# Will this change to a Trainium2 kernel pass its check?

The kernel runs 3 model parts in a row (gpt2xl, stablelm, starcoder3) on the 8 cores of one Trainium2 chip. It is written with Tile and Bass and kept as a source tree under src/, which a build step joins into one file. The check builds it, runs it in the instruction-level simulator with the race detector on, and compares the outputs with a reference. The source before the change passes.

## The change

~~~diff
--- a/src/common/consts.py
+++ b/src/common/consts.py
@@ -36,5 +36,7 @@
     nc.gpsimd.memset(stage, 1.0)
     nc.gpsimd.affine_select(stage, stage, [[-16, 8], [-1, 16]], ALU.is_equal, 0.0, base=0, channel_multiplier=1)
     nc.vector.memset(m.pick, 0.0)
-    nc.vector.tensor_reduce(m.pick[:, 32:48], stage.rearrange("p r a -> p a r"), mybir.AxisListType.X, ALU.max)
+    nc.vector.tensor_reduce(m.pick[:, 48:64], stage.rearrange("p r a -> p a r"), mybir.AxisListType.X, ALU.max)
+def rows_of(m, first, n):
+    return m.pick[:, 48 - first:48 - first + n]
 
--- a/src/common/norm.py
+++ b/src/common/norm.py
@@ -16,10 +16,10 @@
     s.last(m.dve, st, mv)
     return mark
 def scales(m, s, mv, eps, mark):
-    g, n = m.nc.gpsimd, mv.shape[0]
+    g, lo, n = m.nc.gpsimd, mv.start_partition(), mv.shape[0]
     m.pool.wait(mark)
     m.pool.wait(m.pool.tick(g.tensor_scalar(mv[:, 1:2], mv[:, 1:2], eps, None, ALU.add)))
-    m.pool.wait(m.pool.tick(g.tensor_tensor(mv[:, 2:3], mv[:, 1:2], m.minus_half[0:n, :], ALU.pow)))
+    m.pool.wait(m.pool.tick(g.tensor_tensor(mv[:, 2:3], mv[:, 1:2], m.minus_half[lo:lo + n, :], ALU.pow)))
     mark = m.pool.tick(g.tensor_scalar(mv[:, 3:4], mv[:, 0:1], mv[:, 2:3], -1.0, ALU.mult, ALU.mult))
     s.last(m.pool, mv, m.minus_half)
     return mark
--- a/src/common/tables.py
+++ b/src/common/tables.py
@@ -7,12 +7,12 @@
     m.ones = p("ones", "K", 768, [128, 128])
     m.cols1 = p("cols1", "K", 1024, [128, 64], F32)
     m.cols2 = p("cols2", "K", 1280, [128, 80], F32)
-    m.pick = p("pick", "K", 1600, [128, 80])
+    m.pick = p("pick", "K", 4032, [128, 112])
     m.minus_half = p("minus_half", "K", 1792, [128, 1], F32)
     m.warm = p("warm", "K", 2304, [128, 1], F32)
-    m.stage2 = p("stage2", "K", 4032, [80, 128])
+    m.stage2 = p("stage2", "H", 768, [80, 128])
     m.silu_free = [(), ()]
-    m.y0all = [m.nc.dram_tensor(f"y0all{h}", [8, 48, 1600], BF16)[:, :, :] for h in range(2)]
+    m.y0all = [m.nc.dram_tensor(f"y0all{n}", [8, rows, 1600], BF16)[:, :, :] for n, rows in enumerate((32, 64))]
     m.y1all = m.nc.dram_tensor("y1all", [8, 32, 2048], BF16)[:, :, :]
     m.y2all = m.nc.dram_tensor("y2all", [24, 3072], BF16)[:, :]
 
--- a/src/gpt2xl/config.py
+++ b/src/gpt2xl/config.py
@@ -6,7 +6,9 @@
 FF = 800
 FT = 7
 CHUNKS = [(n * 400, 400) for n in range(4)]
-HALVES = [(0, 48), (64, 112)]
+ROWS = 96
+def place(b):
+    return (b - 2) % 6
 def krows(k):
     return min(128, D - 128 * k)
 def frows(f):
--- a/src/gpt2xl/down.py
+++ b/src/gpt2xl/down.py
@@ -1,7 +1,7 @@
 from src.common import flip
 from src.gpt2xl import config as c
 def run(m, s, b, banks):
-    nc, at, hid = m.nc, 128 * (b % 3), m.hid[b // 3]
+    nc, at, hid = m.nc, 128 * (c.place(b) % 3), m.hid[c.place(b) // 3]
     for n, (a, size) in enumerate(c.CHUNKS):
         m.pe.wait(*banks[n].freed)
         for f in range(6):
--- a/src/gpt2xl/exchanges.py
+++ b/src/gpt2xl/exchanges.py
@@ -1,20 +1,22 @@
 from src.gpt2xl import config as c
 def scatter_mix(m, x, half):
-    lo, hi = c.HALVES[half]
-    x.scatter(m.mixown[lo:hi, :, :], m.mix[half][:, :, 0:192], "R (S a) i f -> S (i a) R f")
-    x.scatter(m.mix24[lo:hi, :, :], m.mix[half][:, :, 192:256], "R (S a) i f -> S (i a) R f")
+    for blocks in ((0, 2), (2, 3)) if not half else ((0, 3),):
+        lo = 16 * c.place(3 * half + blocks[0])
+        hi = lo + 16 * (blocks[1] - blocks[0])
+        src = m.mix[half][:, blocks[0]:blocks[1], :]
+        x.scatter(m.mixown[lo:hi, :, :], src[:, :, 0:192], "R (S a) i f -> S (i a) R f")
+        x.scatter(m.mix24[lo:hi, :, :], src[:, :, 192:256], "R (S a) i f -> S (i a) R f")
 def gather_h2(m, x):
     for h in range(2):
-        x.gather(m.h2T[h].rearrange("p r k t -> p r (k t)"), m.h2own[h].rearrange("p k t -> p (k t)"), "R p f -> S p R f")
+        x.gather(m.h2T[h].rearrange("p r k t -> p r (k t)"), m.h2own[:, h].rearrange("p k t -> p (k t)"), "R p f -> S p R f")
 def scatter_part(m, x, b):
     x.scatter(m.recv[b], m.part[b], "R (S a) n -> S (R a) n")
-def send_y0(m, x, half):
-    lo, hi = c.HALVES[half]
-    x.to_rank0(m.y0all[half], lambda rank: m.y0all[half][rank, :, :], m.y0[lo:hi, :])
-    m.nc.sync.dma_start(m.y0all[half][0, :, :], m.y0[lo:hi, :])
-def store_y0(m, half):
-    for i in range(3):
-        at = 384 * half + 128 * i
-        m.nc.sync.dma_start(m.outs[0][at:at + 128, :].rearrange("(r a) n -> r a n", r=8), m.y0all[half][:, 16 * i:16 * i + 16, :],
-                            cond=m.pid == 0)
+def send_y0(m, x, n):
+    lo, hi = ((64, 96), (0, 64))[n]
+    x.to_rank0(m.y0all[n], lambda rank: m.y0all[n][rank, :, :], m.y0[lo:hi, :])
+    m.nc.sync.dma_start(m.y0all[n][0, :, :], m.y0[lo:hi, :])
+def store_y0(m, n):
+    for i, b in enumerate(((0, 1), (2, 3, 4, 5))[n]):
+        m.nc.sync.dma_start(m.outs[0][128 * b:128 * b + 128, :].rearrange("(r a) n -> r a n", r=8),
+                            m.y0all[n][:, 16 * i:16 * i + 16, :], cond=m.pid == 0, max_dma_last_dim=1600)
 
--- a/src/gpt2xl/finish.py
+++ b/src/gpt2xl/finish.py
@@ -1,18 +1,19 @@
 from concourse import mybir
 from src.common import gemm
+from src.common.consts import rows_of
 from src.gpt2xl import config as c
 ALU = mybir.AluOpType
-def run(m, s, half, banks, chunks, after=None):
-    lo, hi = c.HALVES[half]
-    for n, (a, size) in enumerate(chunks):
-        bank = banks[n % len(banks)]
-        ps = bank.f32[lo:hi, 0:size]
-        pairs = [(m.pick[:, 32 - 16 * i:80 - 16 * i], m.recv[3 * half + i][:, a:a + size]) for i in range(3)]
+def run(m, s, blocks, banks, chunks, after=None):
+    lo, n = 16 * c.place(blocks[0]), 16 * len(blocks)
+    for i, (a, size) in enumerate(chunks):
+        bank = banks[i % len(banks)]
+        ps = bank.f32[lo:lo + n, 0:size]
+        pairs = [(rows_of(m, 16 * j, n), m.recv[b][:, a:a + size]) for j, b in enumerate(blocks)]
         m.dve.wait(gemm.chain(m, s, ps, bank, pairs))
-        mark = m.dve.tick(m.nc.vector.tensor_tensor(m.y0[lo:hi, a:a + size], ps, m.xres[lo:hi, a:a + size], ALU.add))
+        mark = m.dve.tick(m.nc.vector.tensor_tensor(m.y0[lo:lo + n, a:a + size], ps, m.xres[lo:lo + n, a:a + size], ALU.add))
         bank.freed = (mark,)
         s.last(m.dve, bank.f32, m.xres, m.y0)
         if after:
-            mark = after(n, a, size, mark)
+            mark = after(i, a, size, mark)
     return mark
 
--- a/src/gpt2xl/loads.py
+++ b/src/gpt2xl/loads.py
@@ -16,9 +16,9 @@
 def owned(m, s):
     parts = []
     for b in range(c.BLOCKS):
-        lo = 16 * (b % 3) + 64 * (b // 3)
+        lo = 16 * c.place(b)
         parts.append((m.xown[lo:lo + 16, :], m.ins["gpt2xl_x"][bass.ds(m.pid * 16 + 128 * b, 16), :]))
-    return m.stream.load(s, m.xown, parts), m.stream.load(s, m.rowb, [(m.rowb, m.ins["gpt2xl_b_o"][None, :].partition_broadcast(112))])
+    return m.stream.load(s, m.xown, parts), m.stream.load(s, m.rowb, [(m.rowb, m.ins["gpt2xl_b_o"][None, :].partition_broadcast(96))])
 def bias_down(m, s):
-    return m.stream.load(s, m.rowd, [(m.rowd, m.ins["gpt2xl_b_down"][None, :].partition_broadcast(112))])
+    return m.stream.load(s, m.rowd, [(m.rowd, m.ins["gpt2xl_b_down"][None, :].partition_broadcast(96))])
 
--- a/src/gpt2xl/norm2.py
+++ b/src/gpt2xl/norm2.py
@@ -5,20 +5,18 @@
 ALU = mybir.AluOpType
 CUT = 900
 def run(m, s, stats_mark, banks):
-    st, mv = m.st[0][0:112, :, :], m.mv[0][0:112, :]
+    st, mv = m.st[0][0:c.ROWS, :, :], m.mv[0][0:c.ROWS, :]
     mark = norm.aggregate(m, s, st, mv, 4, stats_mark)
     mark = norm.scales(m, s, mv, c.EPS, mark)
     ready = [norm.centred(m, s, line, m.xhat2[:, a:b], m.xres[:, a:b], mv, mark)
              for line, a, b in ((m.dve, 0, CUT), (m.act, CUT, c.D))]
     m.pool.wait(mark)
-    pad = [m.pool.tick(m.nc.gpsimd.memset(t[64:128, 12, :], 0.0)) for t in m.h2own]
-    s.last(m.pool, *m.h2own)
-    tiles = [(128 * k, c.krows(k)) for k in range(c.KT)]
+    pad = m.pool.tick(m.nc.gpsimd.memset(m.h2own[64:128, :, 12, :], 0.0))
+    s.last(m.pool, m.h2own)
     gains, biases = columns(m, 30, 43)
-    for h, (lo, hi) in enumerate(c.HALVES):
-        ps = flip.transposes(m, s, m.xhat2[lo:hi, :], tiles, banks[2 * h:2 * h + 2], 9, *ready)
-        dst = lambda k, t=m.h2own[h]: t[0:c.krows(k), k, :]
-        flip.scaled(m, s, ps, dst, gains, biases, *pad)
+    ps = flip.transposes(m, s, m.xhat2, [(128 * k, c.krows(k)) for k in range(c.KT)], banks, 9, *ready)
+    ps = [(t.rearrange("p (h t) -> p h t", h=2), mark, bank) for t, mark, bank in ps]
+    flip.scaled(m, s, ps, lambda k: m.h2own[0:c.krows(k), :, k, :], gains, biases, pad)
     return ready
 def with_bias(m, s, loaded, ready):
     m.pool.settle()
--- a/src/gpt2xl/plan.py
+++ b/src/gpt2xl/plan.py
@@ -10,26 +10,26 @@
     m.xhat = [p(f"centred{i}", "F", 3072 + 3200 * i, [128, c.D]) for i in range(3)]
     m.PT = [p(f"PT{i}", "F", 7680 + 4608 * i, [128, 6, c.HALF]) for i in range(2)]
     m.mix = [p(f"mix{h}", "F", 16896 + 1536 * h, [128, 3, 256]) for h in range(2)]
-    m.mixown = p("mixown", "F", 0, [112, 8, 192])
-    m.mix24 = p("mix24", "F", 3072, [112, 8, 64])
-    m.mixT = p("mixT", "F", 4096, [128, c.KT, 112])
-    m.xhat2 = p("xhat2", "F", 7680, [112, c.D])
-    m.h2own = [p(f"h2own{h}", "F", 10880 + 1248 * h, [128, c.KT, 48]) for h in range(2)]
+    m.mixown = p("mixown", "F", 0, [96, 8, 192])
+    m.mix24 = p("mix24", "F", 3072, [96, 8, 64])
+    m.mixT = p("mixT", "F", 4096, [128, c.KT, 96])
+    m.xhat2 = p("xhat2", "F", 7680, [96, c.D])
+    m.h2own = p("h2own", "F", 10880, [128, 2, c.KT, 48])
     m.part = [p(f"part{b}", "F", 3200 * b, [128, c.D]) for b in range(c.BLOCKS)]
     m.QT = [p(f"QT{h}", "G", 3072 * h, [128, c.SLOTS, c.HALF]) for h in range(2)]
     m.KTr = [p(f"KTr{h}", "G", 6144 + 3072 * h, [128, c.SLOTS, c.HALF]) for h in range(2)]
     m.V = p("V", "G", 12288, [128, c.BLOCKS, c.SLOTS, 65])
     m.hid = [p(f"hid{h}", "G", 5376 * h, [128, c.FT, c.HALF]) for h in range(2)]
-    m.y0 = p("y0own", "G", 10752, [112, c.D])
-    m.xres = p("xres", "H", 0, [112, c.D], F32)
+    m.y0 = p("y0own", "G", 10752, [96, c.D])
+    m.xres = p("xres", "H", 0, [96, c.D], F32)
     m.wo = p("wo", "A", 0, [128, c.KT, c.D])
     m.wup = p("wup", "B", 0, [128, c.KT, c.FF])
     m.wdn = p("wdn", "B", 20800, [128, 6, c.D])
     m.wdn6 = p("wdn6", "B", 40000, [128, 400])
     m.wup6 = p("wup6", "F", 13408, [128, c.KT, 128])
-    m.xown = p("xown", "D", 0, [112, c.D])
-    m.rowb = p("rowb", "D", 3200, [112, c.D])
-    m.rowd = p("rowd", "G", 10752, [112, c.D])
+    m.xown = p("xown", "D", 0, [96, c.D])
+    m.rowb = p("rowb", "D", 3200, [96, c.D])
+    m.rowd = p("rowd", "G", 10752, [96, c.D])
     m.stage1 = p("stage1", "H", 0, [26, 128])
     m.stage1b = p("stage1b", "H", 256, [4, 128])
     m.stage1c = p("stage1c", "H", 512, [33, 128])
--- a/src/gpt2xl/project.py
+++ b/src/gpt2xl/project.py
@@ -3,17 +3,12 @@
 from src.gpt2xl import config as c
 ALU = mybir.AluOpType
 def residual(m, s, free, loaded):
-    g = m.nc.gpsimd
     m.pool.settle()
-    m.pool.wait(free)
-    m.pool.wait(m.pool.tick(g.memset(m.xres[32:64, :], 0.0)), *loaded)
-    for lo, hi in c.HALVES:
-        m.pool.settle()
-        mark = m.pool.tick(g.tensor_tensor(m.xres[lo:hi, :], m.xown[lo:hi, :], m.rowb[lo:hi, :], ALU.add))
+    m.pool.wait(free, *loaded)
+    m.pool.tick(m.nc.gpsimd.tensor_tensor(m.xres, m.xown, m.rowb, ALU.add))
     s.last(m.pool, m.xres, m.xown, m.rowb)
-    return mark
 def turned(m, s, banks):
-    nc, n = m.nc, 112
+    nc, n = m.nc, c.ROWS
     pad = m.pool.tick(nc.gpsimd.memset(m.mixT[64:128, 12, :], 0.0))
     s.last(m.pool, m.mixT)
     flat = m.mixown.rearrange("p r f -> p (r f)")
@@ -29,14 +24,14 @@
     nc = m.nc
     for n, (a, size) in enumerate(c.CHUNKS):
         bank = banks[n]
-        ps = bank.f32[0:112, 0:size]
+        ps = bank.f32[0:c.ROWS, 0:size]
         pairs = [(m.mixT[:, k, :], m.wo[:, k, a:a + size]) for k in range(c.KT)]
         m.dve.wait(gemm.chain(m, s, ps, bank, pairs, *ready))
         mark = m.dve.tick(nc.vector.tensor_tensor(m.xres[:, a:a + size], ps, m.xres[:, a:a + size], ALU.add))
         bank.freed = (mark,)
         s.last(m.dve, bank.f32)
         m.dve.wait(mark)
-        mark = m.dve.tick(nc.vector.bn_stats(m.st[0][0:112, n, :], m.xres[:, a:a + size]))
+        mark = m.dve.tick(nc.vector.bn_stats(m.st[0][0:c.ROWS, n, :], m.xres[:, a:a + size]))
     s.last(m.dve, m.xres, m.st[0])
     return mark
 
--- a/src/schedule.py
+++ b/src/schedule.py
@@ -33,14 +33,10 @@
         rows = loads.owned(m, s)
         keys3.load(m, s, m.Kn, "k_past")
         weights(m, s, [(m.wg, "stablelm_w_gate"), (m.wu, "stablelm_w_up")])
-        for t in (m.mixown, m.mix24):
-            m.pool.tick(m.nc.gpsimd.memset(t[32:64, :, :], 0.0))
-        s.last(m.pool, m.mixown, m.mix24)
-        m.pool.settle()
         constants3.signed_sine(m, s)
         pads.later(m, s)
-        staged = consts.turned(m, s, m.stage1c, m.cols1, 30, 33, m.bank[6])
-        consts.turned(m, s, m.stage2, m.cols2, 0, 80, m.bank[7])
+        consts.turned(m, s, m.stage1c, m.cols1, 30, 33, m.bank[6])
+        staged = consts.turned(m, s, m.stage2, m.cols2, 0, 80, m.bank[7])
         project.residual(m, s, staged, rows)
 def gpt2xl_middle(m, x):
     state = ({}, {}, {})
@@ -70,51 +66,62 @@
     exchanges.scatter_part(m, x, b)
 def gpt2xl_down(m, x):
     low, high = m.bank[0:4], m.bank[4:8]
-    for b in range(4):
+    for b in range(3):
         block(m, x, b, (high, low)[b % 2])
     centred = {}
     def sums(s):
-        mark = finish.run(m, s, 0, high, c2.STATS, enter2.statistics(m, s))
+        mark = finish.run(m, s, (0, 1), low, c2.STATS, enter2.statistics(m, s))
         centred[0] = enter2.centre(m, s, mark)
-    block(m, x, 4, low, sums)
+    block(m, x, 3, low, sums)
     with section(m, "turn2") as s:
         enter2.turn(m, s, centred[0], m.bank[4])
     enter2.gather(m, x)
     enter3.gather_residual(m, x)
     exchanges.send_y0(m, x, 0)
-    block(m, x, 5, m.bank[5:8] + m.bank[0:1])
+    block(m, x, 4, high)
+    exchanges.store_y0(m, 0)
+    block(m, x, 5, low)
 def stablelm_up(m, x):
     with section(m, "hidden_a") as s:
-        for f in range(4):
-            hidden2.run(m, s, f, m.bank[1 + 2 * (f % 2):3 + 2 * (f % 2)])
+        for f in range(3):
+            hidden2.run(m, s, f, m.bank[4 + 2 * (f % 2):6 + 2 * (f % 2)])
             if not f:
-                after = m.pe.mark()
-                weights(m, s, [(m.w3[:, :, 0:384], "starcoder3_w_q"), (m.w3[:, :, 384:416], "starcoder3_w_k"), (m.w3[:, :, 416:448], "starcoder3_w_v")], after)
+                names = ((m.w3[:, :, 0:384], "w_q"), (m.w3[:, :, 384:416], "w_k"), (m.w3[:, :, 416:448], "w_v"))
+                weights(m, s, [(t, "starcoder3_" + name) for t, name in names], m.pe.mark())
                 m.stream.load(s, m.b3, [(m.b3[:, a:a + n], m.ins["starcoder3_" + name][None, :]) for a, name, n in ((0, "b_q", 384), (384, "b_k", 32), (416, "b_v", 32))])
                 m.stream.load(s, m.bo3, [(m.bo3, m.ins["starcoder3_b_o"][None, :])])
     with section(m, "finish_b") as s:
-        finish.run(m, s, 1, m.bank[5:8], c1.CHUNKS)
+        finish.run(m, s, (2, 3, 4, 5), m.bank[0:4], c1.CHUNKS)
     exchanges.send_y0(m, x, 1)
-    exchanges.store_y0(m, 0)
     with section(m, "hidden_b") as s:
-        for f in range(4, c2.FT):
-            hidden2.run(m, s, f, m.bank[1 + 2 * (f % 2):3 + 2 * (f % 2)])
+        for f in range(3, c2.FT):
+            hidden2.run(m, s, f, m.bank[4 + 2 * (f % 2):6 + 2 * (f % 2)])
         down2.pad(m, s)
 def stablelm_down(m, x):
-    with section(m, "down2_0") as s:
-        weights(m, s, [(m.wo3, "starcoder3_w_o")])
-        down2.run(m, s, 0, m.bank[4:8])
-    enter3.gather_parts(m, x)
-    with section(m, "down2_1") as s:
-        down2.run(m, s, 1, m.bank[0:4])
-    down2.scatter(m, x)
+    for n in range(4):
+        with section(m, f"down2_{n}") as s:
+            if not n:
+                weights(m, s, [(m.wo3, "starcoder3_w_o")])
+            down2.chunk(m, s, 0, n, m.bank[n])
+        enter3.gather_parts(m, x, n)
+    down2.scatter(m, x, 0)
+    with section(m, "rows3") as s:
+        for n in range(2):
+            down2.chunk(m, s, 1, n, m.bank[4 + n])
+        mark = enter3.rows(m, s, m.bank[0:4])
+        m.sp.wait(mark)
+        ready = enter3.centre(m, s, mark)
+        for n in range(2, 4):
+            down2.chunk(m, s, 1, n, m.bank[4 + n])
+    exchanges.store_y0(m, 1)
+    return ready
 def starcoder3(m, x):
-    with section(m, "enter3") as s:
-        mark = enter3.rows(m, s, m.bank[4:8])
-        ready = enter3.centre(m, s, mark)
+    ready = stablelm_down(m, x)
+    with section(m, "project3") as s:
         h3 = enter3.turn(m, s, ready, m.bank[0])
         project3.run(m, s, h3, m.bank[1])
     project3.scatter(m, x)
+    down2.scatter(m, x, 1)
     with section(m, "finish2") as s:
         down2.finish(m, s, m.bank[2:6])
     down2.send(m, x)
@@ -122,13 +129,12 @@
         ready = rotary3.run(m, s, m.bank[0])
         past, new = m.bank[1:3], m.bank[3]
         views, marks = scores3.raw(m, s, ready, past, new)
+        m.sp.wait(marks[1])
         mark = scores3.minus_max(m, s, views, marks, new, past, m.bank[0])
         marks = scores3.exponentials(m, s, views, mark, new, past)
-        m.sp.wait(marks[0])
         values3.run(m, s, marks, m.bank[4], m.bank[5])
+    down2.store(m)
     values3.gather(m, x)
-    exchanges.store_y0(m, 1)
-    down2.store(m)
     with section(m, "output3") as s:
         output3.run(m, s, m.bank[6])
     output3.send(m, x)
@@ -141,7 +147,7 @@
 def run(m):
     prologue(m)
     gpt2xl_attention(m)
-    phase(m, 6, [m.mixown, m.mix24, *m.h2T], gpt2xl_middle)
+    phase(m, 8, [m.mixown, m.mix24, *m.h2T], gpt2xl_middle)
     phase(m, 11, [*m.recv, m.h1T, m.y0odd, *m.y0all], gpt2xl_down, stablelm_up)
-    phase(m, 10, [m.p16, m.p8, *m.recv2, m.q72, m.kn, m.vn, m.mixall, m.y1all, m.y2all], stablelm_down, starcoder3)
+    phase(m, 19, [*m.p16, *m.p8, *m.recv2, m.q72, m.kn, m.vn, m.mixall, m.y1all, m.y2all], starcoder3)
 
--- a/src/stablelm/down.py
+++ b/src/stablelm/down.py
@@ -1,36 +1,40 @@
 from concourse import mybir
 from src.common import flip, gemm
+from src.common.consts import rows_of
 from src.stablelm import config as c
 ALU = mybir.AluOpType
-def run(m, s, j, banks, *ready):
-    n = 64 if j else 128
-    for i, (bank, (a, size)) in enumerate(zip(banks, c.CHUNKS)):
-        ps = bank.f32[0:n, 0:size]
-        pairs = [(m.hid2[0:c.frows(f), f, 128 * j:128 * j + n], m.wd2[0:c.frows(f), f, a:a + size]) for f in range(c.FT)]
-        mark = gemm.chain(m, s, ps, bank, pairs, *ready)
-        flip.copied(m, s, (m.dve, m.act)[i % 2], m.part2[j][0:n, a:a + size], ps, mark, bank)
+OWN = slice(64, 96)
+def chunk(m, s, j, n, bank):
+    a, rows = 512 * n, 64 if j else 128
+    ps = bank.f32[0:rows, :]
+    pairs = [(m.hid2[0:c.frows(f), f, 128 * j:128 * j + rows], m.wd2[0:c.frows(f), f, a:a + 512]) for f in range(c.FT)]
+    out = m.part2[4][0:rows, a:a + 512] if j else m.part2[n]
+    flip.copied(m, s, (m.dve, m.act)[n % 2], out, ps, gemm.chain(m, s, ps, bank, pairs), bank)
 def pad(m, s):
-    m.pool.tick(m.nc.gpsimd.memset(m.part2[1][64:128, :], 0.0))
-    s.last(m.pool, m.part2[1])
-def scatter(m, x):
-    for j in range(2):
-        x.scatter(m.recv2[j], m.part2[j], "R (S a) n -> S (R a) n")
+    m.pool.settle()
+    m.pool.tick(m.nc.gpsimd.memset(m.part2[4][64:128, :], 0.0))
+    s.last(m.pool, m.part2[4])
+def scatter(m, x, j):
+    for n in range(4) if not j else (4,):
+        out = m.recv2[0][:, 512 * n:512 * n + 512] if not j else m.recv2[1]
+        x.scatter(out, m.part2[n], "R (S a) n -> S (R a) n")
 def finish(m, s, banks):
+    y = m.y0[OWN, :]
     for bank, (a, size) in zip(banks, c.CHUNKS):
-        ps = bank.f32[0:32, 0:size]
-        pairs = [(m.pick[:, 32 - 16 * j:64 - 16 * j], m.recv2[j][:, a:a + size]) for j in range(2)]
+        ps = bank.f32[OWN, 0:size]
+        pairs = [(rows_of(m, 16 * j, 32), m.recv2[j][:, a:a + size]) for j in range(2)]
         m.dve.wait(gemm.chain(m, s, ps, bank, pairs))
         cut = min(size, c.DIN - a)
-        mark = m.dve.tick(m.nc.vector.tensor_tensor(m.y1[:, a:a + cut], ps[:, 0:cut], m.y0[0:32, a:a + cut], ALU.add))
+        mark = m.dve.tick(m.nc.vector.tensor_tensor(m.y1[OWN, a:a + cut], ps[:, 0:cut], y[:, a:a + cut], ALU.add))
         if cut < size:
-            mark = m.dve.tick(m.nc.vector.tensor_tensor(m.y1[:, a + cut:a + size], ps[:, cut:size], m.y0[0:32, 0:size - cut], ALU.add))
+            mark = m.dve.tick(m.nc.vector.tensor_tensor(m.y1[OWN, a + cut:a + size], ps[:, cut:size], y[:, 0:size - cut], ALU.add))
         bank.freed = (mark,)
         s.last(m.dve, bank.f32, m.y1, m.y0)
 def send(m, x):
-    x.to_rank0(m.y1all, lambda rank: m.y1all[rank, :, :], m.y1)
-    m.nc.sync.dma_start(m.y1all[0, :, :], m.y1)
+    x.to_rank0(m.y1all, lambda rank: m.y1all[rank, :, :], m.y1[OWN, :])
+    m.nc.sync.dma_start(m.y1all[0, :, :], m.y1[OWN, :])
 def store(m):
     for j, owners in ((0, 8), (1, 4)):
         m.nc.sync.dma_start(m.outs[1][128 * j:128 * j + 16 * owners, :].rearrange("(r a) n -> r a n", a=16),
-                            m.y1all[0:owners, 16 * j:16 * j + 16, :], cond=m.pid == 0)
+                            m.y1all[0:owners, 16 * j:16 * j + 16, :], cond=m.pid == 0, max_dma_last_dim=2048)
 
--- a/src/stablelm/enter.py
+++ b/src/stablelm/enter.py
@@ -2,24 +2,25 @@
 from src.common import norm
 from src.stablelm import config as c
 ALU = mybir.AluOpType
+OWN = slice(64, 96)
 def statistics(m, s):
     def after(n, a, size, mark):
         m.dve.wait(mark)
-        mark = m.dve.tick(m.nc.vector.bn_stats(m.st2[:, n, :], m.y0[0:32, a:a + size]))
+        mark = m.dve.tick(m.nc.vector.bn_stats(m.st2[OWN, n, :], m.y0[OWN, a:a + size]))
         s.last(m.dve, m.st2, m.y0)
         return mark
     return after
 def centre(m, s, mark):
-    mark = norm.aggregate(m, s, m.st2, m.mv2, 4, mark, again=1)
-    mark = norm.scales(m, s, m.mv2, c.EPS, mark)
-    return (norm.centred(m, s, m.dve, m.xhatl[:, 0:1600], m.y0[0:32, :], m.mv2, mark),
-            norm.centred(m, s, m.act, m.xhatl[:, 1600:2048], m.y0[0:32, 0:448], m.mv2, mark))
+    st, mv, out, y = m.st2[OWN, :, :], m.mv2[OWN, :], m.xhatl[OWN, :], m.y0[OWN, :]
+    mark = norm.scales(m, s, mv, c.EPS, norm.aggregate(m, s, st, mv, 4, mark, again=1))
+    return (norm.centred(m, s, m.dve, out[:, 0:1600], y, mv, mark),
+            norm.centred(m, s, m.act, out[:, 1600:2048], y[:, 0:448], mv, mark))
 def turn(m, s, ready, bank):
     nc = m.nc
     ps = bank.bf16[:, 0:512]
     m.pe.wait(*ready, *bank.freed)
     for k in range(c.KT):
-        inst = nc.tensor.transpose(ps[:, 32 * k:32 * k + 32], m.xhatl[:, 128 * k:128 * k + 128], m.ident[0:32, 0:32])
+        inst = nc.tensor.transpose(ps[:, 32 * k:32 * k + 32], m.xhatl[OWN, 128 * k:128 * k + 128], m.ident[OWN, OWN])
     mark = m.pe.tick(inst)
     s.last(m.pe, m.xhatl, m.ident, bank.f32)
     gain, bias = (m.cols2[:, a:a + 16].unsqueeze(2).to_broadcast([128, 16, 16]) for a in (0, 16))
--- a/src/stablelm/plan.py
+++ b/src/stablelm/plan.py
@@ -5,15 +5,15 @@
     m.wg = p("wg", "C", 0, [128, c.KT, c.FF])
     m.wu = p("wu", "C", 22528, [128, c.KT, c.FF])
     m.wd2 = p("wd2", "A", 0, [128, c.FT, c.D])
-    m.xhatl = p("xhatl", "F", 4096, [32, c.D])
-    m.h1own = [p(f"h1own{j}", "F", 8192 + 512 * j, [128, c.KT, 16]) for j in range(2)]
+    m.xhatl = p("xhatl", "F", 2048, [96, c.D])
+    m.h1own = [p(f"h1own{j}", "G", 13952 + 512 * j, [128, c.KT, 16]) for j in range(2)]
     m.h1T = p("h1T", "B", 0, [128, 16, 256])
     m.gained = p("gained", "F", 0, [128, 2, 256], F32)
-    m.part2 = [p(f"part2{j}", "B", 8448 + 4096 * j, [128, c.D]) for j in range(2)]
+    m.part2 = [p(f"part2{n}", "B", 8448 + 1024 * n, [128, 512]) for n in range(4)] + [p("part24", "B", 12544, [128, c.D])]
     m.hid2 = p("hid2", "G", 0, [128, c.FT, c.T])
     m.silu = [p(f"silu{i}", "G", 2304 + 768 * i, [128, c.T], F32) for i in range(2)]
     m.recv2 = [p(f"recv2{j}", "F", 9600 + 4096 * j, [128, c.D]) for j in range(2)]
-    m.y1 = p("y1own", "G", 4096, [32, c.D])
-    m.st2 = p("st2", "K", 1824, [32, 5, 6], F32)
-    m.mv2 = p("mv2", "K", 2272, [32, 4], F32)
+    m.y1 = p("y1own", "G", 4096, [96, c.D])
+    m.st2 = p("st2", "K", 1824, [96, 5, 6], F32)
+    m.mv2 = p("mv2", "K", 2272, [96, 4], F32)
 
--- a/src/starcoder3/enter.py
+++ b/src/starcoder3/enter.py
@@ -1,36 +1,37 @@
 from concourse import bass, mybir
-from src.common import gemm, norm
+from src.common import norm
+from src.common.consts import rows_of
 from src.starcoder3 import config as c
 ALU = mybir.AluOpType
-def gather_parts(m, x):
-    x.gather(m.p16, m.part2[0][1:33:2, :], "R p n -> S (R p) n")
-    x.gather(m.p8, m.part2[0][33:49:2, :], "R p n -> S (R p) n")
+def gather_parts(m, x, n):
+    x.gather(m.p16[n], m.part2[n][1:33:2, :], "R p n -> S (R p) n")
+    x.gather(m.p8[n], m.part2[n][33:49:2, :], "R p n -> S (R p) n")
 def gather_residual(m, x):
-    x.gather(m.y0odd, m.y0[1:16:2, :], "R p n -> S (R p) n")
+    x.gather(m.y0odd, m.y0[65:80:2, :], "R p n -> S (R p) n")
 def rows(m, s, banks):
-    nc = m.nc
+    nc, one, odd = m.nc, m.ident[0:24, 0:24], m.y0odd[0:24, :]
     for n, bank in enumerate(banks):
         a = 512 * n
-        ps = bank.f32[0:24, :]
-        pairs = [(m.pick[:, 32:56], m.p16[:, a:a + 512]), (m.pick8, m.p8[:, a:a + 512])]
-        m.dve.wait(gemm.chain(m, s, ps, bank, pairs))
-        cut = min(512, 1600 - a)
-        mark = m.dve.tick(nc.vector.tensor_tensor(m.x3[:, a:a + cut], ps[:, 0:cut], m.y0odd[0:24, a:a + cut], ALU.add))
+        ps, cut = bank.f32[0:24, :], min(512, 1600 - a)
+        m.pe.wait(*bank.freed)
+        nc.tensor.matmul(ps, rows_of(m, 0, 24), m.p16[n], start=True, stop=False)
+        nc.tensor.matmul(ps, m.pick8, m.p8[n], start=False, stop=False)
         if cut < 512:
-            mark = m.dve.tick(nc.vector.tensor_tensor(m.x3[:, a + cut:a + 512], ps[:, cut:512], m.y0odd[0:24, 0:512 - cut], ALU.add))
+            nc.tensor.matmul(ps[:, cut:512], one, odd[:, 0:512 - cut], start=False, stop=False)
+        m.act.wait(m.pe.tick(nc.tensor.matmul(ps[:, 0:cut], one, odd[:, a:a + cut], start=False, stop=True)))
+        s.last(m.pe, bank.f32, m.pick, m.pick8, m.p16[n], m.p8[n], m.y0odd, m.ident)
+        mark = m.act.tick(nc.scalar.copy(m.x3[:, a:a + 512], ps))
         bank.freed = (mark,)
-        s.last(m.dve, bank.f32, m.y0odd)
+        s.last(m.act, bank.f32, m.x3)
         m.dve.wait(mark)
         mark = m.dve.tick(nc.vector.bn_stats(m.st3[:, n, :], m.x3[:, a:a + 512]))
     s.last(m.dve, m.x3, m.st3)
     return mark
 def centre(m, s, mark):
-    m.pool.wait(mark)
+    mark = norm.scales(m, s, m.mv3, c.EPS, norm.aggregate(m, s, m.st3, m.mv3, 4, mark, again=2))
+    ready = [norm.centred(m, s, line, m.xhat3[:, a:b], m.x3[:, a:b], m.mv3, mark) for line, a, b in ((m.dve, 0, 1280), (m.act, 1280, 2048))]
     whole = m.pool.tick(m.nc.gpsimd.tensor_copy(m.x3[:, 2048:3072], m.x3[:, 0:1024]))
     s.last(m.pool, m.x3)
-    mark = norm.aggregate(m, s, m.st3, m.mv3, 4, mark, again=2)
-    mark = norm.scales(m, s, m.mv3, c.EPS, mark)
-    ready = [norm.centred(m, s, line, m.xhat3[:, a:b], m.x3[:, a:b], m.mv3, mark) for line, a, b in ((m.dve, 0, 1280), (m.act, 1280, 2048))]
     m.stream.load(s, m.x3own, [(m.x3own, m.x3[:, bass.ds(m.pid * 384, 384)])], whole, reads=(m.x3,))
     return ready
 def turn(m, s, ready, bank):
--- a/src/starcoder3/plan.py
+++ b/src/starcoder3/plan.py
@@ -8,8 +8,8 @@
     m.y0odd = p("y0odd", "B", 16896, [64, 1600])
     m.w3 = p("w3", "B", 20800, [128, c.KT, 448])
     m.wo3 = p("wo3", "C", 0, [128, c.KT, 384])
-    m.p16 = p("p16", "D", 0, [128, 2048])
-    m.p8 = p("p8", "D", 4096, [64, 2048])
+    m.p16 = [p(f"p16{n}", "D", 1024 * n, [128, 512]) for n in range(4)]
+    m.p8 = [p(f"p8{n}", "D", 4096 + 1024 * n, [64, 512]) for n in range(4)]
     m.x3 = p("x3", "D", 8192, [24, c.D])
     m.xhat3 = p("xhat3", "D", 14336, [24, 2048])
     m.y3 = p("y3", "D", 0, [24, 384])
~~~

## Review

This look opens the schedule: in which order do sections and exchanges stand before the change?

~~~text
$ cat -n src/schedule.py | sed -n '1,80p'
1	from src.common import consts, exchange
2	from src.common.lines import section
3	from src.common.stream import tiled
4	from src.gpt2xl import attention, down, exchanges, finish, front, loads, norm2, pads, project, up, vectors
5	from src.gpt2xl import config as c1
6	from src.stablelm import config as c2
7	from src.stablelm import down as down2
8	from src.stablelm import enter as enter2
9	from src.stablelm import hidden as hidden2
10	from src.starcoder3 import constants as constants3
11	from src.starcoder3 import enter as enter3
12	from src.starcoder3 import keys as keys3
13	from src.starcoder3 import output as output3
14	from src.starcoder3 import project as project3
15	from src.starcoder3 import rotary as rotary3
16	from src.starcoder3 import scores as scores3
17	from src.starcoder3 import values as values3
18	def weights(m, s, names, *after):
19	    for dst, name in names:
20	        m.stream.load(s, dst, tiled(dst, m.ins[name]), *after)
21	def prologue(m):
22	    front.start(m)
23	    vectors.first(m)
24	    consts.make(m)
25	    scratch = m.mixT.rearrange("p k t -> p (k t)")
26	    consts.pick(m, scratch[:, 0:128].rearrange("p (r a) -> p r a", r=8))
27	    constants3.pick8(m, scratch[0:64, 128:192].rearrange("p (r a) -> p r a", r=8))
28	    constants3.make(m)
29	    pads.first(m)
30	def gpt2xl_attention(m):
31	    front.run(m)
32	    with section(m, "own") as s:
33	        rows = loads.owned(m, s)
34	        keys3.load(m, s, m.Kn, "k_past")
35	        weights(m, s, [(m.wg, "stablelm_w_gate"), (m.wu, "stablelm_w_up")])
36	        for t in (m.mixown, m.mix24):
37	            m.pool.tick(m.nc.gpsimd.memset(t[32:64, :, :], 0.0))
38	        s.last(m.pool, m.mixown, m.mix24)
39	        m.pool.settle()
40	        constants3.signed_sine(m, s)
41	        pads.later(m, s)
42	        staged = consts.turned(m, s, m.stage1c, m.cols1, 30, 33, m.bank[6])
43	        consts.turned(m, s, m.stage2, m.cols2, 0, 80, m.bank[7])
44	        project.residual(m, s, staged, rows)
45	def gpt2xl_middle(m, x):
46	    state = ({}, {}, {})
47	    attention.run_a(m, state)
48	    exchanges.scatter_mix(m, x, 0)
49	    attention.run_b(m, state)
50	    exchanges.scatter_mix(m, x, 1)
51	    with section(m, "project") as s:
52	        rowd = loads.bias_down(m, s)
53	        mixT = project.turned(m, s, m.bank[0:2])
54	        pads.repeated(m, s)
55	        mark = project.multiply(m, s, mixT, m.bank[2:6])
56	        ready = norm2.run(m, s, mark, m.bank[6:8] + m.bank[0:2])
57	        norm2.with_bias(m, s, (rowd,), ready)
58	    exchanges.gather_h2(m, x)
59	    with section(m, "keys") as s:
60	        keys3.turn(m, s, m.bank[2:6])
61	    with section(m, "up0") as s:
62	        up.run(m, s, 0, m.bank[0:4], lambda mark: (weights(m, s, [(m.wd2, "stablelm_w_down")], mark), keys3.load(m, s, m.V3, "v_past")))
63	    with section(m, "up1") as s:
64	        up.run(m, s, 1, m.bank[0:4])
65	def block(m, x, b, banks, before=None):
66	    with section(m, f"down{b}") as s:
67	        if before:
68	            before(s)
69	        down.run(m, s, b, banks)
70	    exchanges.scatter_part(m, x, b)
71	def gpt2xl_down(m, x):
72	    low, high = m.bank[0:4], m.bank[4:8]
73	    for b in range(4):
74	        block(m, x, b, (high, low)[b % 2])
75	    centred = {}
76	    def sums(s):
77	        mark = finish.run(m, s, 0, high, c2.STATS, enter2.statistics(m, s))
78	        centred[0] = enter2.centre(m, s, mark)
79	    block(m, x, 4, low, sums)
80	    with section(m, "turn2") as s:
~~~

Lines 25 to 29 and 76 to 79 of src/schedule.py show where pick is made and where the first finish ran; m.pick was staged in mixT. This look opens the file that src/schedule.py line 1 imports as exchange. How do scatter and gather take semaphores?

~~~text
$ cat -n src/common/exchange.py | sed -n '1,80p'
1	from concourse import mybir
2	from concourse.replica_groups import get_cc_xor_peer_info
3	CHIP = [list(range(8))]
4	class Phase:
5	    def __init__(self, m, cc):
6	        self.m, self.cc, self.used = m, cc, 0
7	    def slot(self):
8	        self.used += 1
9	        return self.cc.sems[self.used - 1]
10	    def gather(self, out, src, pattern, **sizes):
11	        sem = self.slot()
12	        inc = self.cc.remote_dma_broadcast_einops(out, src, remote_sem=sem, repeat=pattern, sizes=sizes)
13	        self.cc.wait_inc(sem, inc, acquire=[out])
14	    def scatter(self, out, src, pattern, **sizes):
15	        sem = self.slot()
16	        inc = self.cc.remote_dma_broadcast_einops(out, src, remote_sem=sem, rearrange=pattern, sizes=sizes)
17	        self.cc.wait_inc(sem, inc, acquire=[out])
18	    def to_rank0(self, out, dst, src):
19	        cc, sem = self.cc, self.slot()
20	        peers = [get_cc_xor_peer_info(rank, rank) for rank in range(8)]
21	        total = sum(p.peer_dma_mask.bit_count() for p in peers[1:])
22	        for arm in self.m.tc.SwitchCoreId([mybir.EngineType.Pool]):
23	            rank = arm.logical % 8
24	            if rank:
25	                peer = get_cc_xor_peer_info(arm.logical, rank, node_id_4=arm.node_id_4)
26	                cc.remote_dma(dst(rank), src, remote_sem=sem, pid=peer.peer_pid, routing_id=peer.peer_routing_id,
27	                              dma_engine_mask=peer.peer_dma_mask)
28	            else:
29	                cc.wait_entry_barrier(synchronizes=[out])
30	                cc.wait_inc(sem, total, acquire=[out])
31	def opened(m, outs, sems):
32	    return m.tc.collective(replica_groups=CHIP, sems=sems, shared_outs=outs)
~~~

exchange.py lines 7 to 17 take one semaphore per gather or scatter. This look reads the rest of the schedule: what does each phase count?

~~~text
$ cat -n src/schedule.py | sed -n '80,146p'
80	    with section(m, "turn2") as s:
81	        enter2.turn(m, s, centred[0], m.bank[4])
82	    enter2.gather(m, x)
83	    enter3.gather_residual(m, x)
84	    exchanges.send_y0(m, x, 0)
85	    block(m, x, 5, m.bank[5:8] + m.bank[0:1])
86	def stablelm_up(m, x):
87	    with section(m, "hidden_a") as s:
88	        for f in range(4):
89	            hidden2.run(m, s, f, m.bank[1 + 2 * (f % 2):3 + 2 * (f % 2)])
90	            if not f:
91	                after = m.pe.mark()
92	                weights(m, s, [(m.w3[:, :, 0:384], "starcoder3_w_q"), (m.w3[:, :, 384:416], "starcoder3_w_k"), (m.w3[:, :, 416:448], "starcoder3_w_v")], after)
93	                m.stream.load(s, m.b3, [(m.b3[:, a:a + n], m.ins["starcoder3_" + name][None, :]) for a, name, n in ((0, "b_q", 384), (384, "b_k", 32), (416, "b_v", 32))])
94	                m.stream.load(s, m.bo3, [(m.bo3, m.ins["starcoder3_b_o"][None, :])])
95	    with section(m, "finish_b") as s:
96	        finish.run(m, s, 1, m.bank[5:8], c1.CHUNKS)
97	    exchanges.send_y0(m, x, 1)
98	    exchanges.store_y0(m, 0)
99	    with section(m, "hidden_b") as s:
100	        for f in range(4, c2.FT):
101	            hidden2.run(m, s, f, m.bank[1 + 2 * (f % 2):3 + 2 * (f % 2)])
102	        down2.pad(m, s)
103	def stablelm_down(m, x):
104	    with section(m, "down2_0") as s:
105	        weights(m, s, [(m.wo3, "starcoder3_w_o")])
106	        down2.run(m, s, 0, m.bank[4:8])
107	    enter3.gather_parts(m, x)
108	    with section(m, "down2_1") as s:
109	        down2.run(m, s, 1, m.bank[0:4])
110	    down2.scatter(m, x)
111	def starcoder3(m, x):
112	    with section(m, "enter3") as s:
113	        mark = enter3.rows(m, s, m.bank[4:8])
114	        ready = enter3.centre(m, s, mark)
115	        h3 = enter3.turn(m, s, ready, m.bank[0])
116	        project3.run(m, s, h3, m.bank[1])
117	    project3.scatter(m, x)
118	    with section(m, "finish2") as s:
119	        down2.finish(m, s, m.bank[2:6])
120	    down2.send(m, x)
121	    with section(m, "attend3") as s:
122	        ready = rotary3.run(m, s, m.bank[0])
123	        past, new = m.bank[1:3], m.bank[3]
124	        views, marks = scores3.raw(m, s, ready, past, new)
125	        mark = scores3.minus_max(m, s, views, marks, new, past, m.bank[0])
126	        marks = scores3.exponentials(m, s, views, mark, new, past)
127	        m.sp.wait(marks[0])
128	        values3.run(m, s, marks, m.bank[4], m.bank[5])
129	    values3.gather(m, x)
130	    exchanges.store_y0(m, 1)
131	    down2.store(m)
132	    with section(m, "output3") as s:
133	        output3.run(m, s, m.bank[6])
134	    output3.send(m, x)
135	def phase(m, sems, outs, *stages):
136	    with exchange.opened(m, outs, sems) as cc:
137	        x = exchange.Phase(m, cc)
138	        for stage in stages:
139	            stage(m, x)
140	        assert x.used == sems
141	def run(m):
142	    prologue(m)
143	    gpt2xl_attention(m)
144	    phase(m, 6, [m.mixown, m.mix24, *m.h2T], gpt2xl_middle)
145	    phase(m, 11, [*m.recv, m.h1T, m.y0odd, *m.y0all], gpt2xl_down, stablelm_up)
146	    phase(m, 10, [m.p16, m.p8, *m.recv2, m.q72, m.kn, m.vn, m.mixall, m.y1all, m.y2all], stablelm_down, starcoder3)
~~~

This look opens the semaphore lines and sections: what do wait, tick, mark, settle and last do, and what does a section end with?

~~~text
$ cat -n src/common/lines.py | sed -n '1,48p'
1	from contextlib import contextmanager
2	class Line:
3	    def __init__(self, m, name, engine, step=1):
4	        self.name, self.e, self.sem, self.step = name, engine, m.tc.alloc_semaphore("line_" + name), step
5	        self.n, self.seen, self.part = 0, {}, None
6	    def tick(self, inst):
7	        inst.then_inc(self.sem, self.step)
8	        self.n += self.step
9	        return self, self.n, self.part
10	    def wait(self, *marks):
11	        for mark in marks:
12	            if mark is None or mark[2] != self.part or self.seen.get(mark[0].name, 0) >= mark[1]:
13	                continue
14	            self.seen[mark[0].name] = mark[1]
15	            self.e.wait_ge(mark[0].sem, mark[1])
16	    def mark(self):
17	        return self, self.n, self.part
18	    def settle(self):
19	        self.wait(self.mark())
20	class Section:
21	    def __init__(self, m, serial):
22	        self.m, self.ends, self.serial = m, {}, serial
23	    def last(self, line, *tensors):
24	        for t in tensors:
25	            name = t.tensor.name
26	            self.ends.setdefault(name, [self.m.arena.whole[name], {}])[1][line.name] = (line, line.n)
27	    def fill(self, done):
28	        for t, by in self.ends.values():
29	            for line, n in by.values():
30	                done.setdefault((line.sem, n), []).append(t)
31	        for line in self.m.lines:
32	            if line.n:
33	                done.setdefault((line.sem, line.n), [])
34	@contextmanager
35	def section(m, name):
36	    done, s = {}, Section(m, m.sections)
37	    m.sections += 1
38	    for line in m.lines:
39	        line.n, line.seen, line.part = 0, {}, s.serial
40	    with m.tc.tile_critical(name=name, done=done):
41	        yield s
42	        s.fill(done)
43	def make(m):
44	    nc = m.nc
45	    m.sections = 0
46	    m.pe, m.act, m.dve, m.pool, m.sp = (
47	        Line(m, n, e) for n, e in (("pe", nc.tensor), ("act", nc.scalar), ("dve", nc.vector), ("pool", nc.gpsimd), ("sp", nc.sync)))
48	    m.lines = [m.pe, m.act, m.dve, m.pool, m.sp]
~~~

This look opens the memory arena: how are regions A to K placed?

~~~text
$ cat -n src/common/arena.py | sed -n '1,36p'
1	from concourse import mybir
2	BF16, F32 = mybir.dt.bfloat16, mybir.dt.float32
3	P = 128
4	SLAB = 212_800
5	ZONE = dict(
6	    A=0,
7	    B=41_600,
8	    C=84_800,
9	    D=129_856,
10	    E=149_824,
11	    F=166_720,
12	    G=186_688,
13	    H=202_112,
14	    K=208_512,
15	)
16	class Bank:
17	    def __init__(self, nc, n):
18	        self.f32 = nc.alloc_psum_tensor(f"bank{n}", [P, 512], F32)[:]
19	        self.bf16 = self.f32.bitcast(BF16)
20	        self.freed = ()
21	class Arena:
22	    def __init__(self, nc):
23	        self.nc = nc
24	        self.base = (nc.sbuf_base + 31) // 32 * 32
25	        self.slab = nc.alloc_sbuf_tensor("slab", [P, SLAB], mybir.dt.uint8)
26	        self.bank = [Bank(nc, n) for n in range(8)]
27	        self.whole = {b.f32.tensor.name: b.f32 for b in self.bank}
28	    def place(self, name, zone, at, shape, dtype=BF16):
29	        size = 4 if dtype == F32 else 2
30	        for n in shape[1:]:
31	            size *= n
32	        start = ZONE[zone] + at
33	        assert start % 32 == 0 and start + size <= SLAB, (name, start, size)
34	        t = self.nc.alloc_sbuf_tensor_at(name, list(shape), dtype, offset=self.base + start)[:]
35	        self.whole[t.tensor.name] = t
36	        return t
~~~

This look opens the plan of the first layer: which tiles share regions F, G, H and D with the ones the change moves?

~~~text
$ cat -n src/gpt2xl/plan.py | sed -n '1,41p'
1	from src.common.arena import F32
2	from src.gpt2xl import config as c
3	def place(m):
4	    p = m.arena.place
5	    m.hT = [p(f"hT{h}", "D", h * 9984, [128, c.KT, c.HALF]) for h in range(2)]
6	    m.h2T = [p(f"h2T{h}", "D", h * 9984, [128, 8, c.KT, 48]) for h in range(2)]
7	    m.recv = [p(f"recv{b}", "D", b * 3200, [128, c.D]) for b in range(c.BLOCKS)]
8	    m.wq, m.wk, m.wv = (p(f"w{n}", "E", 6656 * i, [128, c.KT, 256]) for i, n in enumerate("qkv"))
9	    m.xt = [p(f"xt{b}", "A", 3200 * b, [128, c.D]) for b in range(c.BLOCKS)]
10	    m.xhat = [p(f"centred{i}", "F", 3072 + 3200 * i, [128, c.D]) for i in range(3)]
11	    m.PT = [p(f"PT{i}", "F", 7680 + 4608 * i, [128, 6, c.HALF]) for i in range(2)]
12	    m.mix = [p(f"mix{h}", "F", 16896 + 1536 * h, [128, 3, 256]) for h in range(2)]
13	    m.mixown = p("mixown", "F", 0, [112, 8, 192])
14	    m.mix24 = p("mix24", "F", 3072, [112, 8, 64])
15	    m.mixT = p("mixT", "F", 4096, [128, c.KT, 112])
16	    m.xhat2 = p("xhat2", "F", 7680, [112, c.D])
17	    m.h2own = [p(f"h2own{h}", "F", 10880 + 1248 * h, [128, c.KT, 48]) for h in range(2)]
18	    m.part = [p(f"part{b}", "F", 3200 * b, [128, c.D]) for b in range(c.BLOCKS)]
19	    m.QT = [p(f"QT{h}", "G", 3072 * h, [128, c.SLOTS, c.HALF]) for h in range(2)]
20	    m.KTr = [p(f"KTr{h}", "G", 6144 + 3072 * h, [128, c.SLOTS, c.HALF]) for h in range(2)]
21	    m.V = p("V", "G", 12288, [128, c.BLOCKS, c.SLOTS, 65])
22	    m.hid = [p(f"hid{h}", "G", 5376 * h, [128, c.FT, c.HALF]) for h in range(2)]
23	    m.y0 = p("y0own", "G", 10752, [112, c.D])
24	    m.xres = p("xres", "H", 0, [112, c.D], F32)
25	    m.wo = p("wo", "A", 0, [128, c.KT, c.D])
26	    m.wup = p("wup", "B", 0, [128, c.KT, c.FF])
27	    m.wdn = p("wdn", "B", 20800, [128, 6, c.D])
28	    m.wdn6 = p("wdn6", "B", 40000, [128, 400])
29	    m.wup6 = p("wup6", "F", 13408, [128, c.KT, 128])
30	    m.xown = p("xown", "D", 0, [112, c.D])
31	    m.rowb = p("rowb", "D", 3200, [112, c.D])
32	    m.rowd = p("rowd", "G", 10752, [112, c.D])
33	    m.stage1 = p("stage1", "H", 0, [26, 128])
34	    m.stage1b = p("stage1b", "H", 256, [4, 128])
35	    m.stage1c = p("stage1c", "H", 512, [33, 128])
36	    m.st = [p(f"st{i}", "K", at, [128, 4, 6], F32) for i, at in enumerate((2304, 2112))]
37	    m.mv = [p(f"mv{i}", "K", at, [128, 4], F32) for i, at in enumerate((2400, 2208))]
38	    m.mx = p("mx", "K", 1760, [128, 3, 2], F32)
39	    m.negm = p("negm", "K", 2432, [128, c.SLOTS, c.BLOCKS])
40	    m.rinv = [p(f"rinv{i}", "K", at, [128, 3], F32) for i, at in enumerate((2496, 2240))]
41	    m.bv = p("bv", "K", 2528, [128, 256])
~~~

This look opens the plan of the third layer: which tiles sit in regions B, D, F, G, H and K at the bytes the change uses?

~~~text
$ cat -n src/starcoder3/plan.py | sed -n '1,48p'
1	from src.common.arena import F32
2	from src.starcoder3 import config as c
3	def place(m):
4	    p = m.arena.place
5	    m.KT3 = p("KT3", "A", 24576, [128, c.PAIRS, c.NJ, 128])
6	    m.Kn = p("Kn", "E", 0, [128, c.PAIRS, c.NJ, 128])
7	    m.V3 = p("V3", "E", 0, [128, c.PAIRS, c.NJ, 128])
8	    m.y0odd = p("y0odd", "B", 16896, [64, 1600])
9	    m.w3 = p("w3", "B", 20800, [128, c.KT, 448])
10	    m.wo3 = p("wo3", "C", 0, [128, c.KT, 384])
11	    m.p16 = p("p16", "D", 0, [128, 2048])
12	    m.p8 = p("p8", "D", 4096, [64, 2048])
13	    m.x3 = p("x3", "D", 8192, [24, c.D])
14	    m.xhat3 = p("xhat3", "D", 14336, [24, 2048])
15	    m.y3 = p("y3", "D", 0, [24, 384])
16	    m.x3own = p("x3own", "D", 1024, [24, 384])
17	    m.mixc = p("mixc", "D", 18432, [128, 24, 24])
18	    m.h3T = p("h3T", "G", 8192, [128, c.KT, 24])
19	    m.q3 = p("q3", "B", 0, [24, 448], F32)
20	    m.q72 = p("q72", "B", 1792, [72, 128], F32)
21	    m.kn = p("kn", "B", 2304, [3, 256], F32)
22	    m.vn = p("vn", "B", 3328, [3, 256], F32)
23	    m.vnb = p("vnb", "B", 4352, [3, 256])
24	    m.turn = [p(f"turn{i}", "B", 4864 + 512 * i, [72, 128], F32) for i in range(2)]
25	    m.turn += [p(f"turn{i}", "D", i * 1024, [3, 256], F32) for i in (2, 3)]
26	    m.qr = p("qr", "B", 5888, [72, 128])
27	    m.kr = p("kr", "B", 6144, [3, 256])
28	    m.qT3 = p("qT3", "B", 6656, [128, 72])
29	    m.kT3 = p("kT3", "B", 6816, [128, 2, 3])
30	    m.mx3 = [p(f"mx3{i}", "B", 6848 + 160 * i, [128, 72]) for i in range(3)]
31	    m.snb = p("snb", "B", 7328, [3, 72])
32	    m.diag = p("diag", "B", 7488, [72, 72])
33	    m.neg72 = p("neg72", "B", 7648, [72, 1], F32)
34	    m.bo3 = p("bo3", "B", 7680, [1, 384])
35	    m.P3 = p("P3", "G", 0, [128, c.NJ, c.NS])
36	    m.pnew = p("pnew", "G", 1600, [3, 72])
37	    m.mixT3 = p("mixT3", "G", 1792, [128, 72])
38	    m.rs = p("rs", "G", 1984, [128, 72], F32)
39	    m.mixall = p("mixall", "G", 2304, [128, 8, 72])
40	    m.b3 = p("b3", "F", 17792, [1, 448])
41	    m.gained3 = p("gained3", "D", 4096, [128, c.KT, 24], F32)
42	    m.mv3 = p("mv3", "K", 2272, [24, 4], F32)
43	    m.cosb = p("cosb", "K", 3040, [72, 64])
44	    m.sinb = p("sinb", "K", 3168, [72, 64])
45	    m.ss = p("ss", "K", 3296, [72, 2, 64], F32)
46	    m.st3 = p("st3", "K", 1952, [24, 6, 6], F32)
47	    m.pick8 = p("pick8", "K", 3808, [64, 24])
48	    m.mask3 = p("mask3", "K", 3872, [3, 2, 3, 12])
~~~

Schedule, lines, arena and both plans are read: the K zone holds 4288 bytes, recv takes D 0 to 19200 and the parts take F 0 to 19200. Open hazards: xhatl over part0 and part1, stage2 in H against xres, pick at K 4032, 19 semaphores, and the load of x3own. What does a stream load wait on?

~~~text
$ cat -n src/common/stream.py | sed -n '1,21p'
1	from src.common.lines import Line
2	RING = 8
3	class Stream:
4	    def __init__(self, m):
5	        self.m, self.n = m, 0
6	        self.slots = [Line(m, f"load{i}", None, step=16) for i in range(RING)]
7	        m.lines += self.slots
8	    def load(self, s, dst, parts, *after, reads=(), by=None):
9	        slot, line = self.slots[self.n % RING], by or self.m.sp
10	        self.n += 1
11	        if slot.n:
12	            line.wait(slot.mark())
13	        line.wait(*after)
14	        for to, src in parts:
15	            mark = slot.tick(line.e.dma_start(to, src))
16	        s.last(slot, dst, *reads)
17	        return mark
18	def tiled(dst, src):
19	    n, rest = divmod(src.shape[0], 128)
20	    parts = [(dst[:, 0:n, :], src[0:n * 128, :].rearrange("(k p) n -> p k n", p=128))]
21	    return parts + ([(dst[0:rest, n, :], src[n * 128:, :])] if rest else [])
~~~

Stream loads wait for the slot and given marks. This look opens the constants: how does turned stage its tile, and which mark does it return as the free mark of project.residual?

~~~text
$ cat -n src/common/consts.py | sed -n '1,39p'
1	from concourse import mybir
2	from src.common.arena import BF16, F32
3	ALU = mybir.AluOpType
4	NEVER = -1e30
5	def make(m):
6	    g = m.nc.gpsimd
7	    g.memset(m.ident, 1.0)
8	    g.affine_select(m.ident, m.ident, [[-1, 128]], ALU.is_equal, 0.0, base=0, channel_multiplier=1)
9	    g.memset(m.mask_qk, 0.0)
10	    g.affine_select(m.mask_qk, m.mask_qk, [[-1, 128]], ALU.is_ge, NEVER, base=0, channel_multiplier=1)
11	    g.memset(m.mask_kq, 0.0)
12	    g.affine_select(m.mask_kq, m.mask_kq, [[1, 128]], ALU.is_ge, NEVER, base=0, channel_multiplier=-1)
13	    g.memset(m.ones, 1.0)
14	    g.memset(m.minus_half, -0.5)
15	    m.nc.scalar.activation(m.warm, m.minus_half, mybir.ActivationFunctionType.Exp)
16	def rows(queue, stage, vector, at, n):
17	    full = n // 128
18	    queue.dma_start(stage[at:at + full, :], vector[0:full * 128].rearrange("(r c) -> r c", c=128))
19	    if n % 128:
20	        queue.dma_start(stage[at + full:at + full + 1, 0:n % 128], vector[full * 128:n][None, :])
21	def columns(m, stage, cols, n, bank):
22	    nc = m.nc
23	    nc.tensor.transpose(m.bank[bank].bf16[:, 0:n], stage[0:n, :], m.ident[0:n, 0:n])
24	    nc.vector.tensor_copy(cols[:, 0:n], m.bank[bank].bf16[:, 0:n])
25	def turned(m, s, stage, cols, at, n, bank, *ready):
26	    ps = bank.bf16[:, 0:n]
27	    m.pe.wait(*ready, *bank.freed)
28	    m.dve.wait(m.pe.tick(m.nc.tensor.transpose(ps, stage[0:n, :], m.ident[0:n, 0:n])))
29	    mark = m.dve.tick(m.nc.vector.tensor_copy(cols[:, at:at + n], ps))
30	    bank.freed = (mark,)
31	    s.last(m.pe, stage, m.ident, bank.f32)
32	    s.last(m.dve, cols, bank.f32)
33	    return mark
34	def pick(m, stage):
35	    nc = m.nc
36	    nc.gpsimd.memset(stage, 1.0)
37	    nc.gpsimd.affine_select(stage, stage, [[-16, 8], [-1, 16]], ALU.is_equal, 0.0, base=0, channel_multiplier=1)
38	    nc.vector.memset(m.pick, 0.0)
39	    nc.vector.tensor_reduce(m.pick[:, 32:48], stage.rearrange("p r a -> p a r"), mybir.AxisListType.X, ALU.max)
~~~

consts.turned returns the vector mark after the copy, so staged now follows stage2. This look reads the normalisation helpers: which engine waits on which mark?

~~~text
$ cat -n src/common/norm.py | sed -n '1,34p'
1	from concourse import mybir
2	ALU = mybir.AluOpType
3	ACT = mybir.ActivationFunctionType
4	def stats(m, s, src, chunks, st, mv, ready, again=0):
5	    nc, n = m.nc, len(chunks)
6	    m.dve.wait(*ready)
7	    for i, (a, size) in enumerate(chunks):
8	        mark = m.dve.tick(nc.vector.bn_stats(st[:, i, :], src[:, a:a + size]))
9	    return aggregate(m, s, st, mv, n, mark, again)
10	def aggregate(m, s, st, mv, n, mark, again=0):
11	    nc = m.nc
12	    m.dve.wait(mark)
13	    if again:
14	        m.dve.wait(m.dve.tick(nc.vector.tensor_copy(st[:, n:n + again, :], st[:, 0:again, :])))
15	    mark = m.dve.tick(nc.vector.bn_aggr(mv[:, 0:2], st[:, 0:n + again, :]))
16	    s.last(m.dve, st, mv)
17	    return mark
18	def scales(m, s, mv, eps, mark):
19	    g, n = m.nc.gpsimd, mv.shape[0]
20	    m.pool.wait(mark)
21	    m.pool.wait(m.pool.tick(g.tensor_scalar(mv[:, 1:2], mv[:, 1:2], eps, None, ALU.add)))
22	    m.pool.wait(m.pool.tick(g.tensor_tensor(mv[:, 2:3], mv[:, 1:2], m.minus_half[0:n, :], ALU.pow)))
23	    mark = m.pool.tick(g.tensor_scalar(mv[:, 3:4], mv[:, 0:1], mv[:, 2:3], -1.0, ALU.mult, ALU.mult))
24	    s.last(m.pool, mv, m.minus_half)
25	    return mark
26	def centred(m, s, line, out, src, mv, *ready):
27	    line.wait(*ready)
28	    if line is m.act:
29	        inst = m.nc.scalar.activation(out, src, ACT.Identity, bias=mv[:, 3:4], scale=mv[:, 2:3])
30	    else:
31	        inst = m.nc.vector.tensor_scalar(out, src, mv[:, 0:1], mv[:, 2:3], ALU.subtract, ALU.mult)
32	    mark = line.tick(inst)
33	    s.last(line, out, src, mv)
34	    return mark
~~~

The load of x3own waits for the mark of the pool copy in x3, which follows the statistics and the scales. Open: for n equal 3 the stop flag covers 64 of 512 columns. This look searches docs for what a matmul group with a partial stop, or a read before stop, means in the simulator.

~~~text
$ grep -rnE 'stop=|accumulation group|start partition|partition 64|starts? at partition' docs
(library or docs, not printed)
~~~

The group rule lies in 02-psum.md near line 169. What does it demand of a stop over 64 of 512 columns?

~~~text
$ cat -n docs/trainium-docs/memories/02-psum.md | sed -n '145,180p'
(library or docs, not printed)
~~~

The docs show a group closed per bank and quadrant by one stop, which the last matmul gives. No hazard fires on the lines read. What does the check of the changed kernel say?

## Verdict

1. The change packs 112 rows into 96, with blocks 0 and 1 at rows 64 to 95, finishes them earlier, splits part2, p16 and p8, and interleaves rows3 with down2.
2. Memory: pick ends at K 4256 of 4288; stage2 leaves it for H 768, where residual waits for the later turned mark (consts.py line 33). h1own at G 13952 starts where y0 ends. xhatl at F 2048 to 6144 overlaps part0 and part1, already scattered; part3 starts at 9600. That Tile orders this reuse is likely, its code was not read.
3. Values: place gives h2own halves (2,3,4) and (5,0,1), and down.py uses the same place. rows_of puts ones at output rows first to first+15. y0[65:80:2] holds the odd rows of block 0.
4. x3own overlaps p16[1], but its load waits for the pool copy, which follows the scales, the statistics, the scalar copies and the matmuls.
5. Slots: 8 in the middle phase; 8+4+3+1+1+1+1 = 19 in the last. The limit on slots in a phase was not printed and stays open.
6. The heaviest risk is the stop over 64 of 512 columns in rows. 02-psum.md describes, for the simulator's group check, one open group per bank and quadrant, closed by stop, so the read is likely accepted.
7. hidden.py, gemm.py and up.py were not read.

Forecast: passes.

## The check

~~~text
tile_stack_gpt2xl_stablelm_starcoder3.py: 42 modules, 1414 lines
Relative error of output 0 in the simulator: 3.959e-03
Relative error of output 1 in the simulator: 5.571e-03
Relative error of output 2 in the simulator: 6.178e-03
1 passed
~~~

## What the pass rests on

The check passed with relative errors of 3.959e-03, 5.571e-03 and 6.178e-03, as the verdict said. This patch hands residual the mark of the stage1c turn once more, with stage2 still in zone H. Does anything else order the read of stage2 before the write of xres?

The mark of the stage2 turn guards H 768 to 1024. The pool engine writes xres over H 0 to 6400 in residual, and the tensor engine reads stage2 there in consts.turned. Both stand in section own, where the hand-written marks order them. With the mark of the stage1c turn the pool engine waits for the vector copy of stage1c, while the transpose of stage2 is issued on the tensor engine with no wait toward the pool engine. The race detector should then name the write of xres and the read of stage2.

~~~diff
--- a/src/schedule.py
+++ b/src/schedule.py
@@ -35,8 +35,8 @@
         weights(m, s, [(m.wg, "stablelm_w_gate"), (m.wu, "stablelm_w_up")])
         constants3.signed_sine(m, s)
         pads.later(m, s)
-        consts.turned(m, s, m.stage1c, m.cols1, 30, 33, m.bank[6])
-        staged = consts.turned(m, s, m.stage2, m.cols2, 0, 80, m.bank[7])
+        staged = consts.turned(m, s, m.stage1c, m.cols1, 30, 33, m.bank[6])
+        consts.turned(m, s, m.stage2, m.cols2, 0, 80, m.bank[7])
         project.residual(m, s, staged, rows)
 def gpt2xl_middle(m, x):
     state = ({}, {}, {})
~~~

Data race: the race detector should raise RaceCondition between the pool write of xres and the tensor engine read of stage2 in section own; the build should succeed.

~~~text
tile_stack_gpt2xl_stablelm_starcoder3.py: 42 modules, 1414 lines
E   concourse.bass_interp.WorkerRaceCondition: Worker process crashed during simulation: 1 (exit code 1), 2 (exit code 1), 3 (exit code 1), 4 (exit code 1), 5 (exit code 1), 6 (exit code 1), 7 (exit code 1), 8 (exit code 1)
E   Worker 1 raised bass_rust.RaceCondition: Single-core race (core 0)
E   WRITE(timed_kernel/xres_149) without proper synchronization with prior op READ(timed_kernel/stage2_103) which is PE instruction #264, but this WRITE is only synchronized with PE instructions through #263.
E   Prior Instruction I-979 :  PE Matmult wait:S[line_dve]>=56 out=[dt.bfloat16@bank7_set:[[1024, 128], [1, 80]]] in=[dt.bfloat16@timed_kernel/ident_94_set:[[128, 80], [1, 80]], dt.bfloat16@timed_kernel/stage2_103_set:[[128, 80], [1, 128]]] start_tensor_calc=True stop_tensor_calc=True is_transpose=True tile_size=(128, 128) tile_position=(0, 0)  update:S[line_pe]++1 layer=timed_kernel
E   Current Instruction I-986 :  PL TensorTensor wait:S[DMAHW0_88]>=16 out=[dt.float32@timed_kernel/xres_149_set:[[1600, 96], [1, 1600]]] in=[dt.bfloat16@timed_kernel/xown_155_set:[[1600, 96], [1, 1600]], dt.bfloat16@timed_kernel/rowb_156_set:[[1600, 96], [1, 1600]]] op=AluOpType.add  update:S[line_pool]++1 layer=timed_kernel
E   Prior READ AP: PhysicalAccessPattern(ap=[[128, 80], [1, 128]], offset=0, dtype=dt.bfloat16, dynamic_ap_info=None, memref='timed_kernel/stage2_103', memsetref='timed_kernel/stage2_103_set', shape_register=None, bass_ap=None)
E   Current WRITE AP: PhysicalAccessPattern(ap=[[1600, 96], [1, 1600]], offset=0, dtype=dt.float32, dynamic_ap_info=None, memref='timed_kernel/xres_149', memsetref='timed_kernel/xres_149_set', shape_register=None, bass_ap=None)
E   Shadow view of prior READ:457
E   Shadow view of current WRITE:679
E   Prior Instruction Traceback:
E     File "test_sim_stack_gpt2xl_stablelm_starcoder3.py", line 1161, in test_tile_stack_gpt2xl_stablelm_starcoder3
E       _rtest()
E     File "test_sim_stack_gpt2xl_stablelm_starcoder3.py", line 867, in test_tile_stack_gpt2xl_stablelm_starcoder3
E       _ret = tile_stack_gpt2xl_stablelm_starcoder3_kernel(tc, ins, outs)
E     File "src/main.py:30, in tile_stack_gpt2xl_stablelm_starcoder3_kernel
E       schedule__run(m)
E     File "src/schedule.py:149, in schedule__run
E       schedule__gpt2xl_attention(m)
E     File "src/schedule.py:39, in schedule__gpt2xl_attention
E       common_consts__turned(m, s, m.stage2, m.cols2, 0, 80, m.bank[7])
E     File "src/common/consts.py:28, in common_consts__turned
E       m.dve.wait(m.pe.tick(m.nc.tensor.transpose(ps, stage[0:n, :], m.ident[0:n, 0:n])))
E   Current Instruction Traceback:
E     File "test_sim_stack_gpt2xl_stablelm_starcoder3.py", line 1161, in test_tile_stack_gpt2xl_stablelm_starcoder3
E       _rtest()
E     File "test_sim_stack_gpt2xl_stablelm_starcoder3.py", line 867, in test_tile_stack_gpt2xl_stablelm_starcoder3
E       _ret = tile_stack_gpt2xl_stablelm_starcoder3_kernel(tc, ins, outs)
E     File "src/main.py:30, in tile_stack_gpt2xl_stablelm_starcoder3_kernel
E       schedule__run(m)
E     File "src/schedule.py:149, in schedule__run
E       schedule__gpt2xl_attention(m)
E     File "src/schedule.py:40, in schedule__gpt2xl_attention
E       gpt2xl_project__residual(m, s, staged, rows)
E     File "src/gpt2xl/project.py:8, in gpt2xl_project__residual
E       m.pool.tick(m.nc.gpsimd.tensor_tensor(m.xres, m.xown, m.rowb, gpt2xl_project__ALU.add))
E   caused by RuntimeError: in instruction I-986: OpDebugInfo(OpDebugInfoData { op_name: None, tensorizer_id: None, filename: Some("tile_stack_gpt2xl_stablelm_starcoder3.py"), lineno: Some(684), bass_funcname: Some("gpt2xl_project__residual"), kernel_name: Some("test_tile_stack_gpt2xl_stablelm_starcoder3:timed_kernel"), 
E   (The other workers' errors are in this exception's `raised`, and on stderr.)
1 failed
~~~

## Why

The change moves stage2 from zone K to H 768, inside the bytes of xres (H 0 to 6400). In section own, src/schedule.py now hands project.residual the mark of the stage2 turn: the vector copy in consts.turned, which waits for the transpose. So the pool add into xres follows the read of stage2. With the stage1c mark instead, the run raised RaceCondition: the write of xres was synchronized with PE instructions only through #263, and the read of stage2 was #264. That run isolates this order alone; the pass bears out the other moves only as a whole.

To carry away: the versions that passed gave residual the mark of the last turn in section own whose stage tile lay under xres; the version given an earlier turn's mark raced.

Read before the verdict: src/schedule.py:1-80, src/common/exchange.py:1-80, src/schedule.py:80-146, src/common/lines.py:1-48, src/common/arena.py:1-36, src/gpt2xl/plan.py:1-41, src/starcoder3/plan.py:1-48, src/common/stream.py:1-21, src/common/consts.py:1-39, src/common/norm.py:1-34, docs/trainium-docs/memories/02-psum.md:145-180.
